# Will this change to a Trainium2 kernel pass its check?

The kernel runs 3 model parts in a row (fnetl, yuan, dsdec) on the 8 cores of one Trainium2 chip. It is written with Tile and Bass and kept as a source tree under src/, which a build step joins into one file. The check builds it, runs it in the instruction-level simulator with the race detector on, and compares the outputs with a reference. The source before the change passes.

## The change

~~~diff
--- a/src/common/setup.py
+++ b/src/common/setup.py
@@ -1,20 +1,14 @@
-from src.common import consts
+from src.common import consts, vectors
 from src.common.arena import Buf
 from src.common.steps import STEP
-from src.common.stream import Load
 from src.common.types import ALU, AXIS_X, BF16, CORES, F32, GROUP, P
 from src.fnetl.config import HALF, TILES
-COLUMNS = [("fnetl_g_a0", 8), ("fnetl_b_a0", 8), ("fnetl_b_m0up", 4), ("yuan_g_a", 16), ("dsdec_cos", 1), ("dsdec_sin", 1)]
 LANDINGS = {"thin0": 4096, "thin1": 4096, "bulk0": 4608, "bulk1": 4608}
-OWN = ("yuan_g_m", 2)
-TOTAL = sum(n for _, n in COLUMNS) + OWN[1]
 def bufs():
     end = STEP["end"]
     return [
         Buf("ident", (P, P), BF16, 0, end),
         Buf("select", (P, len(TILES), HALF), BF16, 0, STEP["norm2.even"]),
-        Buf("vecs", (TOTAL, P), BF16, 0, 0),
-        Buf("cols", (P, TOTAL), F32, 0, end),
         Buf("minus_half", (P, 1), F32, 0, end),
         Buf("ones", (P, P), F32, 0, end),
         *(Buf(f"land.{name}", (P, n), BF16, 0, end, landing=True) for name, n in LANDINGS.items()),
@@ -22,46 +16,18 @@
         Buf("same_token", (P, P), F32, 0, end),
         Buf("mean_of", (CORES, P), F32, 0, end),
     ]
-def loads():
-    out, at = [], 0
-    for name, n in COLUMNS:
-        rotary = name.startswith("dsdec")
-        for i in range(4 if rotary else 1):
-            dst = slice(i * 32, (i + 1) * 32) if rotary else slice(0, P)
-            out.append(
-                Load(
-                    "vecs",
-                    lambda t, at=at, n=n, dst=dst: t[at : at + n, dst],
-                    lambda ins, name=name, w=dst.stop - dst.start: ins[name][:].flatten().rearrange("(k p) -> k p", p=w),
-                    0,
-                )
-            )
-        at += n
-    return out
 def run(k):
     nc = k.nc
     ident = k.sb["ident"]
     consts.identity(nc, ident[:])
     k.ident = ident
+    nc.vector.memset(k.sb["minus_half"][:], -0.5)
     nc.vector.memset(k.sb["ones"][:], 1.0)
     nc.vector.memset(k.sb["one_bf"][:], 1.0)
     nc.vector.memset(k.sb["mean_of"][:], 1.0 / 2048)
+    vectors.selectors(k)
     same_token(k)
-    own_vector(k)
-    nc.vector.memset(k.sb["minus_half"][:], -0.5)
     selections(k)
-    ps = k.ps.flip((0, 1))
-    nc.tensor.transpose(ps[:, :TOTAL], k.sb["vecs"][:, :], ident[:TOTAL, :TOTAL])
-    cols = k.sb["cols"]
-    nc.vector.tensor_copy(cols[:], ps[:, :TOTAL])
-    k.cols, at = {}, 0
-    for name, n in COLUMNS:
-        k.cols[name] = cols[:, at : at + n]
-        at += n
-    k.cols[OWN[0] + " own"] = cols[:, at : at + OWN[1]]
-    for half in range(P // 64):
-        upper = k.cols["dsdec_sin"][half * 64 + 32 : half * 64 + 64, :]
-        nc.vector.tensor_scalar_mul(upper, upper, -1.0)
 def same_token(k):
     nc, same = k.nc, k.sb["same_token"]
     for g in range(P // GROUP):
@@ -72,11 +38,6 @@
             op=ALU.add,
         )
     nc.vector.tensor_scalar_mul(same[:], same[:], 1.0 / 2048)
-def own_vector(k):
-    name, n = OWN
-    pid = k.nc.sync.partition_id()
-    src = k.ins[name][:].rearrange("(k p) -> k p", p=P)
-    k.nc.sync.dma_start(out=k.sb["vecs"][TOTAL - n : TOTAL, :], in_=src[k.bass.ds(pid * n, n), :])
 def selections(k):
     nc, select = k.nc, k.sb["select"]
     nc.vector.memset(select[:], 0.0)
--- /dev/null
+++ b/src/common/vectors.py
@@ -0,0 +1,91 @@
+from dataclasses import dataclass
+from src.common.arena import Buf
+from src.common.steps import STEP
+from src.common.types import BF16, F32, GROUP, P
+@dataclass
+class Row:
+    name: str
+    row: int
+    rows: int = 1
+    at: int = 0
+    cols: int = 1024
+ROWS = [
+    *(Row("fnetl_" + n, i) for i, n in enumerate(("g_a0", "b_a0", "b_m0down", "g_b0", "b_b0"))),
+    Row("yuan_g_m", 32, 4, 0, 512),
+    Row("dsdec_g_a", 64, 4, 0, 512),
+    Row("dsdec_g_m", 64, 4, 512, 512),
+    Row("dsdec_g_c", 96, 1, 0, 512),
+    Row("dsdec_cos", 96, 1, 512, 32),
+    Row("dsdec_sin", 96, 1, 544, 32),
+]
+COLUMNS = [("fnetl_g_a0", 8), ("fnetl_b_a0", 8), ("fnetl_b_m0up", 4), ("yuan_g_a", 16), ("dsdec_cos", 1), ("dsdec_sin", 1)]
+OWN = ("yuan_g_m", 2)
+TOTAL = sum(n for _, n in COLUMNS) + OWN[1]
+def bufs():
+    end = STEP["end"]
+    return [
+        Buf("vrow", (P, 1024), BF16, 0, STEP["norm1"]),
+        Buf("vsel", (P, 5, P), BF16, 0, STEP["norm1"]),
+        Buf("vecs", (TOTAL, P), BF16, 0, STEP["dft"]),
+        Buf("cols", (P, TOTAL), F32, 0, end),
+    ]
+def load(k):
+    nc, vrow, vecs = k.nc, k.sb["vrow"], k.sb["vecs"]
+    at = 0
+    for name, n in COLUMNS:
+        src, dst = k.ins[name][:].flatten(), vecs[at : at + n, :]
+        if name.startswith("dsdec"):
+            dst, src = dst.rearrange("k (c p) -> k c p", p=32), src.partition_broadcast(4).unsqueeze(0)
+        else:
+            src = src.rearrange("(k p) -> k p", p=P)
+        nc.scalar.dma_start(out=dst, in_=src)
+        at += n
+    for r in ROWS:
+        src = k.ins[r.name][:].flatten().rearrange("(k c) -> k c", c=r.cols)
+        nc.scalar.dma_start(out=vrow[r.row : r.row + r.rows, r.at : r.at + r.cols], in_=src)
+def load_own(k):
+    name, n = OWN
+    pid = k.nc.sync.partition_id()
+    src = k.ins[name][:].rearrange("(k p) -> k p", p=P)
+    k.nc.sync.dma_start(out=k.sb["vecs"][TOTAL - n : TOTAL, :], in_=src[k.bass.ds(pid * n, n), :])
+def columns(k):
+    nc, cols = k.nc, k.sb["cols"]
+    ps = k.ps.flip((0, 1))
+    nc.tensor.transpose(ps[:, :TOTAL], k.sb["vecs"][:, :], k.ident[:TOTAL, :TOTAL])
+    nc.vector.tensor_copy(cols[:], ps[:, :TOTAL])
+    k.cols, at = {}, 0
+    for name, n in COLUMNS:
+        k.cols[name] = cols[:, at : at + n]
+        at += n
+    k.cols[OWN[0] + " own"] = cols[:, at : at + OWN[1]]
+    for half in range(P // 64):
+        upper = k.cols["dsdec_sin"][half * 64 + 32 : half * 64 + 64, :]
+        nc.vector.tensor_scalar_mul(upper, upper, -1.0)
+def selectors(k):
+    nc, vsel, ident = k.nc, k.sb["vsel"], k.ident
+    nc.vector.tensor_copy(vsel[:5], ident[:5, :5].unsqueeze(2).to_broadcast([5, 5, P]))
+    for first in (32, 64):
+        rows = slice(first, first + 4)
+        out = vsel[rows, 0, :].rearrange("p (j i) -> p j i", i=GROUP)
+        nc.vector.tensor_copy(out, ident[rows, rows].unsqueeze(2).to_broadcast([4, 4, GROUP]))
+    nc.vector.tensor_copy(vsel[96:97, 0, :], ident[96:97, 96:97].to_broadcast([1, P]))
+def spread(k, out, picks, cols, bank):
+    rows = out.shape[0]
+    ps = k.ps.take(bank, cols=cols.stop - cols.start)
+    for i, (r, pick) in enumerate(picks):
+        lhsT = k.sb["vsel"][r, pick, :rows]
+        k.nc.tensor.matmul(ps[:rows, :], lhsT, k.sb["vrow"][r, cols], start=i == 0, stop=i == len(picks) - 1)
+    k.evac(out, ps[:rows, :])
+def run(k):
+    five = slice(0, 5)
+    for h in range(2):
+        cols = slice(512 * h, 512 * h + 512)
+        for i, pick in enumerate((0, 3, 4)):
+            spread(k, k.sb["f.bc"][:, i, cols], [(five, pick)], cols, 2 + (3 * h + i) % 4)
+        spread(k, k.sb["f.bias"][:, cols], [(five, 1), (five, 2)], cols, 6 + h)
+    spread(k, k.sb["y.gm"][:], [(slice(32, 36), 0)], slice(0, 512), 2)
+    spread(k, k.sb["d.ga"][:], [(slice(64, 68), 0)], slice(0, 512), 3)
+    spread(k, k.sb["d.gm"][:], [(slice(64, 68), 0)], slice(512, 1024), 4)
+    spread(k, k.sb["d.gc"][:], [(slice(96, 97), 0)], slice(0, 512), 5)
+    spread(k, k.sb["d.cs"][:].rearrange("b i f -> b (i f)"), [(slice(96, 97), 0)], slice(512, 576), 6)
+
--- a/src/dsdec/plan.py
+++ b/src/dsdec/plan.py
@@ -24,10 +24,10 @@
         b("wo", (P, HEADS, 2048), BF16, "cache", "mix"),
         b("wgu", (P, 16, 2, 2 * HALF), BF16, "cache", "mlp.last"),
         b("wd", (P, 2, BLOCKS, 2048), BF16, "attend", "mlp.last"),
-        b("ga", (P, 512), BF16, "att.bulk", "query"),
-        b("gm", (P, 512), BF16, "att.bulk", "mix"),
-        b("gc", (SEQS, LAT), BF16, "att.bulk", "attend"),
-        b("cs", (SEQS, 2, 32), BF16, "att.bulk", "attend"),
+        b("ga", (P, 512), BF16, "start", "query"),
+        b("gm", (P, 512), BF16, "start", "mix"),
+        b("gc", (SEQS, LAT), BF16, "start", "attend"),
+        b("cs", (SEQS, 2, 32), BF16, "start", "attend"),
         b("xg", (P, 512), BF16, "query", "mlp.last"),
         b("xT", (P, 4, P), BF16, "query", "mlp.last"),
         b("junk", (P, 512), BF16, "query", "mlp.last"),
@@ -78,16 +78,6 @@
         load(name, lambda t: t[:], lambda ins, name=name: ins["dsdec_w_" + name][:, :, :].rearrange("(k p) h e -> p k (h e)", p=P))
     load("wq", lambda t: t[:], tiles("w_q"))
     load("wkv", lambda t: t[:], tiles("w_kv"))
-    for buf, name in (("ga", "g_a"), ("gm", "g_m")):
-        for j in range(4):
-            load(
-                buf,
-                lambda t, j=j: t[j * 32 : j * 32 + 32, :],
-                lambda ins, j=j, name=name: ins["dsdec_" + name][j * 512 : (j + 1) * 512].partition_broadcast(32),
-            )
-    load("gc", lambda t: t[:], lambda ins: ins["dsdec_g_c"][:].partition_broadcast(SEQS))
-    for i, name in enumerate(("cos", "sin")):
-        load("cs", lambda t, i=i: t[:, i, :], lambda ins, name=name: ins["dsdec_" + name][0].partition_broadcast(SEQS))
     load("wo", lambda t: t[:], tiles("w_o"), "cache")
     for i, name in enumerate(("w_gate", "w_up")):
         load("wgu", lambda t, i=i: t[:, :, i, :], tiles(name), "cache")
--- a/src/fnetl/dft.py
+++ b/src/fnetl/dft.py
@@ -1,8 +1,8 @@
 from src.common.types import F32, P
 from src.fnetl.config import DK, HALF, ROWS, T, TI
 def pads(k):
-    k.nc.gpsimd.memset(k.sb["f.rows"][32:64, :, :], 0.0)
-    k.nc.gpsimd.memset(k.sb["f.xres"][32:64, :], 0.0)
+    k.nc.vector.memset(k.sb["f.rows"][32:64, :, :], 0.0)
+    k.nc.vector.memset(k.sb["f.xres"][32:64, :], 0.0)
 def own_rows(k):
     pid = k.nc.sync.partition_id()
     x = k.ins["fnetl_x"][:, :].rearrange("(r two) d -> two r d", two=2)
--- a/src/fnetl/norm1.py
+++ b/src/fnetl/norm1.py
@@ -28,8 +28,7 @@
     nc, v, bc, res = k.nc, k.sb["f.v"], k.sb["f.bc"], k.sb["f.res"]
     nc.gpsimd.tensor_scalar(res[:], v[:], moments[:, 0:1], rstd, op0=ALU.subtract, op1=ALU.mult)
     nc.gpsimd.tensor_tensor(res[:], res[:], bc[:, 0, :], op=ALU.mult)
-    for i in (1, 2):
-        nc.gpsimd.tensor_tensor(res[:], res[:], bc[:, i, :], op=ALU.add)
+    nc.gpsimd.tensor_tensor(res[:], res[:], k.sb["f.bias"][:], op=ALU.add)
 def send(k, par):
     src = k.sb["f.src1"][:, list(BASE).index(par)]
     k.ex.gather(k.sb["f.x1T." + par][:], src, "R p k t -> S p R k t")
--- a/src/fnetl/norm2.py
+++ b/src/fnetl/norm2.py
@@ -16,8 +16,8 @@
     norms.row_stats(nc, v[own, :], small[own, 20:32].rearrange("p (c s) -> p c s", c=2), moments)
     norms.rsqrt(k, rstd, moments[:, 1:2], EPS)
     norms.normalize(nc, v[own, :], v[own, :], moments, rstd)
-    nc.vector.tensor_tensor(v[own, :], v[own, :], bc[own, 3, :], op=ALU.mult)
-    nc.vector.tensor_tensor(y[own, :], v[own, :], bc[own, 4, :], op=ALU.add)
+    nc.vector.tensor_tensor(v[own, :], v[own, :], bc[own, 1, :], op=ALU.mult)
+    nc.vector.tensor_tensor(y[own, :], v[own, :], bc[own, 2, :], op=ALU.add)
 def landings(nc):
     return {par: nc.dram_tensor("f_out_" + par, [8, HALF, D], BF16) for par in BASE}
 def store(k, par):
--- a/src/fnetl/plan.py
+++ b/src/fnetl/plan.py
@@ -16,7 +16,8 @@
         b("aT", (P, DK, 2 * ROWS), BF16, "dft", "dft"),
         b("cosd", (P, DK, 1024), BF16, "start", "dft"),
         b("sind", (P, DK, 1024), BF16, "start", "dft"),
-        b("bc", (ROWS, 5, 1024), BF16, "start", "norm2.even"),
+        b("bc", (ROWS, 3, 1024), BF16, "start", "norm2.even"),
+        b("bias", (ROWS, 1024), F32, "start", "norm1"),
         b("wup", (P, DK, 512), BF16, "start", "up.even"),
         b("wdn", (P, HK, 1024), BF16, "start", "down.even"),
         b("v", (ROWS, 1024), F32, "norm1", "norm1"),
@@ -59,8 +60,6 @@
                 lambda t, k=k: t[:, k : k + 2, :],
                 lambda ins, k=k, table=table: ins[table][k * P : (k + 2) * P, :].rearrange("(k p) e -> p k e", p=P),
             )
-    for i, name in enumerate(("g_a0", "b_a0", "b_m0down", "g_b0", "b_b0")):
-        load("bc", lambda t, i=i: t[:, i, :], lambda ins, name=name: ins["fnetl_" + name][:].partition_broadcast(ROWS))
     load("wup", lambda t: t[:], lambda ins: ins["fnetl_w_m0up"][:, :].rearrange("(k p) n -> p k n", p=P))
     load("wdn", lambda t: t[:], lambda ins: ins["fnetl_w_m0down"][:, :].rearrange("(k p) n -> p k n", p=P))
     return out
--- a/src/schedule.py
+++ b/src/schedule.py
@@ -1,5 +1,5 @@
 from concourse import bass
-from src.common import exchange, setup
+from src.common import exchange, setup, vectors
 from src.common.kit import Kit
 from src.common.steps import STEP
 from src.dsdec import attend as dsdec_attend
@@ -10,8 +10,8 @@
 from src.yuan import attend, bulk_mlp, bulk_o, prepare, qkv, thin_path
 from src.yuan import plan as yuan_plan
 def run(tc, ins, outs):
-    bufs = setup.bufs() + fnetl_plan.bufs() + yuan_plan.bufs() + dsdec_plan.bufs()
-    loads = setup.loads() + fnetl_plan.loads() + yuan_plan.loads() + dsdec_plan.loads()
+    bufs = setup.bufs() + vectors.bufs() + fnetl_plan.bufs() + yuan_plan.bufs() + dsdec_plan.bufs()
+    loads = fnetl_plan.loads() + yuan_plan.loads() + dsdec_plan.loads()
     with tc.sbuf_pool(name="arena", bufs=1) as sbuf, tc.psum_pool(name="banks", bufs=1) as psum:
         k = Kit(tc, ins, outs, sbuf, psum, bufs, loads)
         k.bass = bass
@@ -20,14 +20,18 @@
         with exchange.opened(tc, landings) as k.ex:
             dft.pads(k)
             k.stream.pump(STEP["start"])
+            vectors.load(k)
+            dft.own_rows(k)
+            vectors.load_own(k)
             setup.run(k)
             fnet(k)
             yuan(k)
             dsdec(k)
 def fnet(k):
-    dft.own_rows(k)
     dft.tables(k)
     dft.positions(k)
+    vectors.columns(k)
+    vectors.run(k)
     norm1.run(k, dft.features(k))
     k.stream.pump(STEP["norm1"])
     for par in ("odd", "even"):
--- a/src/yuan/plan.py
+++ b/src/yuan/plan.py
@@ -29,7 +29,7 @@
         b("wo", (P, HEADS, 2048), BF16, "norm1", "o.bulk"),
         b("wgu", (P, 2 * DK, 2, 2 * HALF), BF16, "norm1", "mlp.bulk"),
         b("wd", (P, 2, BLOCKS, 2048), BF16, "norm1", "mlp.bulk"),
-        b("gm", (P, 512), BF16, "norm1", "mlp.thin"),
+        b("gm", (P, 512), BF16, "start", "mlp.thin"),
         b("part1", (P, 512), BF16, "o.thin", "o.thin"),
         b("recv1", (P, CORES, 512), BF16, "start", "o.thin", on="land.thin0"),
         b("x2", (P, 512), F32, "o.thin", "mlp.thin"),
@@ -68,20 +68,13 @@
     for i, name in enumerate(("w_q", "w_k", "w_v")):
         load("wraw", lambda t, i=i: t[:, :, i, :], tiles(name))
     for i, name in enumerate(("cos", "sin")):
-        for tile, (at, n) in enumerate(TILES):
-            for copy in range(2):
-                load(
-                    "cs",
-                    lambda t, i=i, tile=tile, n=n, copy=copy: t[:n, tile, i, copy * 64 : copy * 64 + 64],
-                    lambda ins, name=name, at=at, n=n: ins["yuan_" + name][at : at + n, :],
-                )
+        load(
+            "cs",
+            lambda t, i=i: t[:, :2, i, :64],
+            lambda ins, name=name: ins["yuan_" + name][: 2 * P, :].rearrange("(t p) f -> p t f", p=P),
+        )
+        load("cs", lambda t, i=i: t[: T - 2 * P, 2, i, :64], lambda ins, name=name: ins["yuan_" + name][2 * P :, :])
     load("wo", lambda t: t[:], tiles("w_o"))
-    for j in range(4):
-        load(
-            "gm",
-            lambda t, j=j: t[j * 32 : j * 32 + 32, :],
-            lambda ins, j=j: ins["yuan_g_m"][j * 512 : (j + 1) * 512].partition_broadcast(32),
-        )
     for i, name in enumerate(("w_gate", "w_up")):
         load("wgu", lambda t, i=i: t[:, :, i, :], tiles(name))
     for u in range(2):
--- a/src/yuan/prepare.py
+++ b/src/yuan/prepare.py
@@ -10,6 +10,8 @@
         nc.vector.scalar_tensor_tensor(w3[:, d, :], high, gain[:, DK + d : DK + d + 1], part, op0=ALU.mult, op1=ALU.add)
 def tables(k):
     nc, cs, csT = k.nc, k.sb["y.cs"], k.sb["y.csT"]
+    for tile, n in ((slice(0, 2), P), (slice(2, 3), T - 2 * P)):
+        nc.gpsimd.tensor_copy(cs[:n, tile, :, 64:], cs[:n, tile, :, :64])
     ps = k.ps.flip((0, 1))
     for i in range(2):
         for tile, (at, n) in enumerate(TILES):
~~~

## Review

The diff moves own_rows ahead of setup.run, adds buffers vrow, vsel and f.bias to the Buf lists that src/schedule.py joins, and moves vecs to vectors.bufs() with a longer step range. How does src/schedule.py order the calls, the buffers and the stream in the source before the change?

~~~text
$ cat -n src/schedule.py | sed -n '1,80p'
1	from concourse import bass
2	from src.common import exchange, setup
3	from src.common.kit import Kit
4	from src.common.steps import STEP
5	from src.dsdec import attend as dsdec_attend
6	from src.dsdec import cache, finish, query
7	from src.dsdec import plan as dsdec_plan
8	from src.fnetl import dft, handover, mlp, norm1, norm2
9	from src.fnetl import plan as fnetl_plan
10	from src.yuan import attend, bulk_mlp, bulk_o, prepare, qkv, thin_path
11	from src.yuan import plan as yuan_plan
12	def run(tc, ins, outs):
13	    bufs = setup.bufs() + fnetl_plan.bufs() + yuan_plan.bufs() + dsdec_plan.bufs()
14	    loads = setup.loads() + fnetl_plan.loads() + yuan_plan.loads() + dsdec_plan.loads()
15	    with tc.sbuf_pool(name="arena", bufs=1) as sbuf, tc.psum_pool(name="banks", bufs=1) as psum:
16	        k = Kit(tc, ins, outs, sbuf, psum, bufs, loads)
17	        k.bass = bass
18	        k.out_landings = {**norm2.landings(k.nc), **bulk_mlp.landings(k.nc)}
19	        landings = k.sb.landings() + [t[:, :, :] for t in k.out_landings.values()]
20	        with exchange.opened(tc, landings) as k.ex:
21	            dft.pads(k)
22	            k.stream.pump(STEP["start"])
23	            setup.run(k)
24	            fnet(k)
25	            yuan(k)
26	            dsdec(k)
27	def fnet(k):
28	    dft.own_rows(k)
29	    dft.tables(k)
30	    dft.positions(k)
31	    norm1.run(k, dft.features(k))
32	    k.stream.pump(STEP["norm1"])
33	    for par in ("odd", "even"):
34	        norm1.send(k, par)
35	        mlp.up(k, par)
36	        mlp.down(k, par)
37	        norm2.run(k, par)
38	        if par == "odd":
39	            handover.send(k)
40	        norm2.store(k, par)
41	def yuan(k):
42	    prepare.fold(k)
43	    prepare.tables(k)
44	    prepare.masks(k)
45	    qkv.run(k)
46	    attend.last_tile(k)
47	    thin_path.project(k)
48	    thin_path.mlp(k, thin_path.attended(k))
49	    k.stream.pump(STEP["att.bulk"])
50	    for tile in (1, 0):
51	        attend.full_tile(k, tile)
52	    bulk_o.project(k)
53	    bulk_o.attended(k)
54	    bulk_mlp.token_norms(k)
55	    bulk_mlp.gate_up(k)
56	    bulk_mlp.down(k)
57	    bulk_mlp.output(k)
58	def dsdec(k):
59	    k.stream.pump(STEP["cache"])
60	    cache.run(k)
61	    query.run(k)
62	    k.stream.pump(STEP["attend"])
63	    dsdec_attend.run(k)
64	    finish.run(k)
~~~

The diff declares vrow, vsel and vecs with Buf from src/common/arena.py and gives vrow and vsel the last step norm1 and vecs the last step dft. How does that file place buffers by first and last step?

~~~text
$ cat -n src/common/arena.py | sed -n '1,80p'
1	from dataclasses import dataclass
2	from concourse import mybir
3	SBUF_BYTES = 212_800
4	ALIGN = 64
5	@dataclass
6	class Buf:
7	    name: str
8	    shape: tuple
9	    dtype: object
10	    born: int
11	    dies: int
12	    landing: bool = False
13	    on: str = ""
14	    offset: int = -1
15	    @property
16	    def bytes(self):
17	        n = mybir.dt.size(self.dtype)
18	        for d in self.shape[1:]:
19	            n *= d
20	        return -(-n // ALIGN) * ALIGN
21	def place(bufs):
22	    placed = []
23	    for b in sorted((b for b in bufs if not b.on), key=lambda b: (b.born, -(b.dies - b.born), -b.bytes)):
24	        rivals = sorted((o for o in placed if o.born <= b.dies and b.born <= o.dies), key=lambda o: o.offset)
25	        at = 0
26	        for o in rivals:
27	            if at + b.bytes <= o.offset:
28	                break
29	            at = max(at, o.offset + o.bytes)
30	        b.offset = at
31	        assert at + b.bytes <= SBUF_BYTES, f"{b.name}: {b.bytes} bytes do not fit at step {b.born} (at {at})"
32	        placed.append(b)
33	    return {b.name: b for b in bufs}
34	class Arena:
35	    def __init__(self, pool, bufs):
36	        self.pool, self.plan, self.live = pool, place(bufs), {}
37	    def open(self, name):
38	        if name not in self.live:
39	            b = self.plan[name]
40	            self.live[name] = self.view(b) if b.on else self.pool.tile(list(b.shape), b.dtype, name=name, tag=name, offset=b.offset)
41	        return self.live[name]
42	    def view(self, b):
43	        base, n = self.open(b.on), 1
44	        for d in b.shape[1:]:
45	            n *= d
46	        flat = base[: b.shape[0], :n]
47	        names = [f"d{i}" for i in range(1, len(b.shape))]
48	        sizes = dict(zip(names[1:], b.shape[2:]))
49	        return flat.rearrange(f"p ({' '.join(names)}) -> p {' '.join(names)}", **sizes)
50	    __getitem__ = open
51	    def landings(self):
52	        return [self.open(b.name)[:] for b in self.plan.values() if b.landing]
~~~

src/schedule.py lines 20 to 31 place own_rows, tables, positions and norm1 after setup.run, and src/common/arena.py lines 23 to 32 share bytes only between disjoint step ranges. The hazards are SBUF capacity at step start and norm1, byte sharing, PSUM banks and queue order. What step ranges and sizes has src/fnetl/plan.py?

~~~text
$ cat -n src/fnetl/plan.py | sed -n '1,68p'
1	from src.common.arena import Buf
2	from src.common.steps import STEP
3	from src.common.stream import Load
4	from src.common.types import BF16, F32, P
5	from src.fnetl.config import BASE, DK, HALF, HK, ROWS, T, TI, TILES, TOKENS
6	X1 = {"odd": "land.bulk0", "even": "land.thin0"}
7	X2 = {"odd": "land.bulk1", "even": "land.thin1"}
8	def bufs():
9	    def b(name, shape, dtype, born, dies, on=""):
10	        return Buf("f." + name, shape, dtype, STEP[born], STEP[dies], on=on)
11	    out = [
12	        b("rows", (ROWS, 2, T), BF16, "start", "dft"),
13	        b("x", (P, TI, 1024), BF16, "start", "dft"),
14	        b("xres", (ROWS, 1024), BF16, "start", "norm1"),
15	        b("tT", (P, TI, 2 * ROWS), BF16, "start", "dft"),
16	        b("aT", (P, DK, 2 * ROWS), BF16, "dft", "dft"),
17	        b("cosd", (P, DK, 1024), BF16, "start", "dft"),
18	        b("sind", (P, DK, 1024), BF16, "start", "dft"),
19	        b("bc", (ROWS, 5, 1024), BF16, "start", "norm2.even"),
20	        b("wup", (P, DK, 512), BF16, "start", "up.even"),
21	        b("wdn", (P, HK, 1024), BF16, "start", "down.even"),
22	        b("v", (ROWS, 1024), F32, "norm1", "norm1"),
23	        b("xhat", (ROWS, 1024), BF16, "norm1", "norm1"),
24	        b("res", (ROWS, 1024), F32, "norm1", "norm2.even"),
25	        b("src1", (P, 2, DK, HALF), BF16, "norm1", "up.even"),
26	        b("small", (P, 64), F32, "norm1", "norm2.even"),
27	        b("over", (P, 200), F32, "norm2.odd", "norm2.odd"),
28	        b("diag", (HALF, HALF), F32, "norm2.odd", "norm2.odd"),
29	    ]
30	    for par in BASE:
31	        out += [
32	            b("x1T." + par, (P, 8, DK, HALF), BF16, "start", "up." + par, on=X1[par]),
33	            b("hT." + par, (P, HK, TOKENS), BF16, "up." + par, "down." + par),
34	            b("part." + par, (P, len(TILES), 1024), BF16, "down." + par, "norm2." + par),
35	            b("recv." + par, (P, len(TILES), 1024), BF16, "start", "norm2." + par, on=X2[par]),
36	            b("v2." + par, (ROWS, 1024), F32, "norm2." + par, "norm2." + par),
37	            b("y." + par, (ROWS, 1024), BF16, "norm2." + par, "norm2." + par),
38	        ]
39	    return out
40	def rows_of(ap, parity):
41	    return ap.rearrange("(r two) d -> two r d", two=2)[parity]
42	def loads():
43	    out = []
44	    def load(buf, dst, src, step="start"):
45	        out.append(Load("f." + buf, dst, src, STEP[step]))
46	    for i, table in enumerate(("fnetl_cos_t", "fnetl_sin_t")):
47	        for par, base in BASE.items():
48	            load(
49	                "rows",
50	                lambda t, base=base, i=i: t[base : base + HALF, i, :],
51	                lambda ins, table=table, par=par: rows_of(ins[table][:, :], 1 if par == "odd" else 0),
52	            )
53	    for i in range(TI):
54	        load("x", lambda t, i=i: t[:, i, :], lambda ins, i=i: ins["fnetl_x"][i * P : (i + 1) * P, :])
55	    for k in range(0, DK, 2):
56	        for buf, table in (("cosd", "fnetl_cos_d"), ("sind", "fnetl_sin_d")):
57	            load(
58	                buf,
59	                lambda t, k=k: t[:, k : k + 2, :],
60	                lambda ins, k=k, table=table: ins[table][k * P : (k + 2) * P, :].rearrange("(k p) e -> p k e", p=P),
61	            )
62	    for i, name in enumerate(("g_a0", "b_a0", "b_m0down", "g_b0", "b_b0")):
63	        load("bc", lambda t, i=i: t[:, i, :], lambda ins, name=name: ins["fnetl_" + name][:].partition_broadcast(ROWS))
64	    load("wup", lambda t: t[:], lambda ins: ins["fnetl_w_m0up"][:, :].rearrange("(k p) n -> p k n", p=P))
65	    load("wdn", lambda t: t[:], lambda ins: ins["fnetl_w_m0down"][:, :].rearrange("(k p) n -> p k n", p=P))
66	    return out
~~~

The diff keeps own_rows and pads in src/fnetl/dft.py but moves the pads to the vector engine and own_rows earlier. Which tiles and banks do own_rows, tables, positions and features use?

~~~text
$ cat -n src/fnetl/dft.py | sed -n '1,75p'
1	from src.common.types import F32, P
2	from src.fnetl.config import DK, HALF, ROWS, T, TI
3	def pads(k):
4	    k.nc.gpsimd.memset(k.sb["f.rows"][32:64, :, :], 0.0)
5	    k.nc.gpsimd.memset(k.sb["f.xres"][32:64, :], 0.0)
6	def own_rows(k):
7	    pid = k.nc.sync.partition_id()
8	    x = k.ins["fnetl_x"][:, :].rearrange("(r two) d -> two r d", two=2)
9	    xres = k.sb["f.xres"]
10	    from_row = k.bass.ds(pid * HALF, HALF)
11	    k.nc.sync.dma_start(out=xres[0:HALF, :], in_=x[1, from_row, :])
12	    k.nc.sync.dma_start(out=xres[64:ROWS, :], in_=x[0, from_row, :])
13	def tables(k):
14	    nc, rows, tT = k.nc, k.sb["f.rows"], k.sb["f.tT"]
15	    for i in range(2):
16	        ps = k.ps.flip((0, 1))
17	        for t in range(TI):
18	            nc.tensor.transpose(ps[:, t * ROWS : (t + 1) * ROWS], rows[:, i, t * P : (t + 1) * P], k.ident[:ROWS, :ROWS])
19	        out = tT[:, :, i * ROWS : (i + 1) * ROWS]
20	        view = ps[:, : TI * ROWS].rearrange("p (t r) -> p t r", t=TI)
21	        if i == 0:
22	            nc.vector.tensor_copy(out, view)
23	        else:
24	            nc.scalar.mul(out, view, -1.0)
25	def positions(k):
26	    nc, x, tT, aT = k.nc, k.sb["f.x"], k.sb["f.tT"], k.sb["f.aT"]
27	    ps = [k.ps.take(b, cols=4 * P) for b in range(2, 6)]
28	    for t in range(TI):
29	        for d in range(DK):
30	            out = ps[d // 2][:, (d % 2) * 256 : (d % 2) * 256 + 2 * ROWS]
31	            first, last = t == 0 and d % 2 == 0, t == TI - 1 and d % 2 == 1
32	            nc.tensor.matmul(out, x[:, t, d * P : (d + 1) * P], tT[:, t, :], start=first, stop=last)
33	    for h in range(4):
34	        view = ps[h][:].rearrange("p (d c) -> p d c", d=2)[:, :, : 2 * ROWS]
35	        k.evac(aT[:, 2 * h : 2 * h + 2, :], view)
36	def features(k):
37	    nc, aT = k.nc, k.sb["f.aT"]
38	    ps = [k.ps.take(b, rows=ROWS) for b in (6, 7)]
39	    for d in range(DK):
40	        for i, table in enumerate((k.sb["f.cosd"], k.sb["f.sind"])):
41	            for h in range(2):
42	                nc.tensor.matmul(
43	                    ps[h][:, :],
44	                    aT[:, d, i * ROWS : (i + 1) * ROWS],
45	                    table[:, d, h * 512 : (h + 1) * 512],
46	                    start=d == 0 and i == 0,
47	                    stop=d == DK - 1 and i == 1,
48	                )
49	    return ps
~~~

The diff replaces two bf16 bias additions of src/fnetl/norm1.py by one f.bias tile. Which engines and tiles stand around that addition?

~~~text
$ cat -n src/fnetl/norm1.py | sed -n '1,60p'
1	from src.common import norms
2	from src.common.types import ALU, F32, P
3	from src.fnetl.config import BASE, DK, EPS, HALF, ROWS
4	def run(k, mixed):
5	    nc, v, xhat, small = k.nc, k.sb["f.v"], k.sb["f.xhat"], k.sb["f.small"]
6	    xres = k.sb["f.xres"]
7	    for h in range(2):
8	        cols = slice(h * 512, (h + 1) * 512)
9	        nc.vector.tensor_tensor(v[:, cols], mixed[h][:, :], xres[:, cols], op=ALU.add)
10	    moments, rstd = small[:ROWS, 0:2], small[:ROWS, 2:3]
11	    stats = small[:ROWS, 4:16].rearrange("p (c s) -> p c s", c=2)
12	    norms.row_stats(nc, v[:], stats, moments)
13	    norms.rsqrt(k, rstd, moments[:, 1:2], EPS)
14	    norms.normalize(nc, xhat[:], v[:], moments, rstd)
15	    turned(k)
16	    residual(k, moments, rstd)
17	def turned(k):
18	    nc, xhat, src = k.nc, k.sb["f.xhat"], k.sb["f.src1"]
19	    ps = k.ps.flip((0, 1))
20	    for d in range(DK):
21	        nc.tensor.transpose(ps[:, d * ROWS : (d + 1) * ROWS], xhat[:, d * P : (d + 1) * P], k.ident[:ROWS, :ROWS])
22	    for i, base in enumerate(BASE.values()):
23	        for d in range(DK):
24	            gain, bias = k.cols["fnetl_g_a0"][:, d : d + 1], k.cols["fnetl_b_a0"][:, d : d + 1]
25	            own = ps[:, d * ROWS + base : d * ROWS + base + HALF]
26	            nc.vector.tensor_scalar(src[:, i, d, :], own, gain, bias, op0=ALU.mult, op1=ALU.add)
27	def residual(k, moments, rstd):
28	    nc, v, bc, res = k.nc, k.sb["f.v"], k.sb["f.bc"], k.sb["f.res"]
29	    nc.gpsimd.tensor_scalar(res[:], v[:], moments[:, 0:1], rstd, op0=ALU.subtract, op1=ALU.mult)
30	    nc.gpsimd.tensor_tensor(res[:], res[:], bc[:, 0, :], op=ALU.mult)
31	    for i in (1, 2):
32	        nc.gpsimd.tensor_tensor(res[:], res[:], bc[:, i, :], op=ALU.add)
33	def send(k, par):
34	    src = k.sb["f.src1"][:, list(BASE).index(par)]
35	    k.ex.gather(k.sb["f.x1T." + par][:], src, "R p k t -> S p R k t")
~~~

The diff calls k.ps.take, k.ps.flip and k.evac, and now holds tiles y.gm, d.ga, d.gm, d.gc, d.cs from step start. Where are these helpers and the readers of bc and the cs tiles in src?

~~~text
$ grep -rnE 'def take|def flip|def evac|ps\.take\(|ps\.flip\(|\.bc"|y\.cs"|\.cs"|\.g[amc]"|k\.cols|\.bias|f\.v"|vecs' src
src/common/kit.py:11:    def evac(self, out, in_, scale=None):
src/common/banks.py:5:    def take(self, bank, cols=512, dtype=F32, rows=P, banks=1):
src/common/banks.py:15:    def flip(self, banks, cols=1024, rows=P):
src/common/setup.py:16:        Buf("vecs", (TOTAL, P), BF16, 0, 0),
src/common/setup.py:33:                    "vecs",
src/common/setup.py:53:    ps = k.ps.flip((0, 1))
src/common/setup.py:54:    nc.tensor.transpose(ps[:, :TOTAL], k.sb["vecs"][:, :], ident[:TOTAL, :TOTAL])
src/common/setup.py:57:    k.cols, at = {}, 0
src/common/setup.py:59:        k.cols[name] = cols[:, at : at + n]
src/common/setup.py:61:    k.cols[OWN[0] + " own"] = cols[:, at : at + OWN[1]]
src/common/setup.py:63:        upper = k.cols["dsdec_sin"][half * 64 + 32 : half * 64 + 64, :]
src/common/setup.py:79:    k.nc.sync.dma_start(out=k.sb["vecs"][TOTAL - n : TOTAL, :], in_=src[k.bass.ds(pid * n, n), :])
src/common/thin_mlp.py:7:    ps = k.ps.take(bank)
src/common/thin_mlp.py:13:    ps = k.ps.flip(banks, cols=3 * 64)
src/common/thin_mlp.py:21:    ps = k.ps.take(bank)
src/common/thin.py:6:    ps = k.ps.flip(banks, cols=512)
src/common/thin.py:34:    ps = k.ps.take(bank, cols=2)
src/fnetl/norm1.py:5:    nc, v, xhat, small = k.nc, k.sb["f.v"], k.sb["f.xhat"], k.sb["f.small"]
src/fnetl/norm1.py:19:    ps = k.ps.flip((0, 1))
src/fnetl/norm1.py:24:            gain, bias = k.cols["fnetl_g_a0"][:, d : d + 1], k.cols["fnetl_b_a0"][:, d : d + 1]
src/fnetl/norm1.py:28:    nc, v, bc, res = k.nc, k.sb["f.v"], k.sb["f.bc"], k.sb["f.res"]
src/fnetl/handover.py:7:    ps = k.ps.flip((0, 1))
src/fnetl/handover.py:16:    ps = k.ps.take(2, cols=HALF)
src/fnetl/mlp.py:9:        bias = k.cols["fnetl_b_m0up"][:, m : m + 1]
src/fnetl/dft.py:16:        ps = k.ps.flip((0, 1))
src/fnetl/dft.py:27:    ps = [k.ps.take(b, cols=4 * P) for b in range(2, 6)]
src/fnetl/dft.py:38:    ps = [k.ps.take(b, rows=ROWS) for b in (6, 7)]
src/dsdec/query.py:13:    nc.vector.tensor_tensor(xg[:], x[:], sb["d.ga"][:], op=ALU.mult)
src/dsdec/query.py:16:    ps = k.ps.take(4, cols=P)
src/dsdec/query.py:23:    flip = k.ps.flip((0, 1), cols=96)
src/dsdec/query.py:27:        ps = k.ps.take(5 + h, rows=32)
src/dsdec/query.py:30:    ps = k.ps.take(7, rows=32, cols=HEADS * ROT)
src/dsdec/newtoken.py:11:    nc.vector.scalar_tensor_tensor(new[:, :LAT], flat[:, :LAT], norm, sb["d.gc"][:], op0=ALU.mult, op1=ALU.mult)
src/dsdec/newtoken.py:22:    ps = k.ps.flip((0, 1), cols=4 * (CC + 1))
src/dsdec/finish.py:7:    ps = k.ps.flip((0, 1), cols=CC * n)
src/dsdec/finish.py:12:        ps = k.ps.take(2 + h, cols=24)
src/dsdec/finish.py:19:    ps = k.ps.take(6)
src/dsdec/finish.py:24:    ps = k.ps.take(7)
src/dsdec/finish.py:27:    nc.vector.tensor_tensor(k.sb["d.xg"][:], ps[:, :], k.sb["d.gm"][:], op=ALU.mult)
src/dsdec/finish.py:38:    ps = k.ps.take(6)
(67 lines in all)
~~~

In src/schedule.py, dft.tables and norm1.run, which transpose, come after own_rows, and src/fnetl/norm1.py reads indices 0 to 2 of f.bc on gpsimd. Which complete source has the bank helper in src/common/?

~~~text
$ grep -rnE . src/common/banks.py
1:from src.common.types import BANK, BF16, F32, P
2:class Banks:
3:    def __init__(self, pool):
4:        self.pool, self.serial, self.turns = pool, 0, {}
5:    def take(self, bank, cols=512, dtype=F32, rows=P, banks=1):
6:        assert cols * (4 if dtype == F32 else 2) <= BANK * banks
7:        self.serial += 1
8:        name = f"ps{bank}_{self.serial}"
9:        return self.pool.tile([rows, cols], dtype, name=name, tag=name, offset=bank * BANK)
10:    def ring(self, *banks):
11:        turn = self.turns[banks] = self.turns.get(banks, -1) + 1
12:        return banks[turn % len(banks)]
13:    def next(self, banks, **kw):
14:        return self.take(self.ring(*banks), **kw)
15:    def flip(self, banks, cols=1024, rows=P):
16:        return self.take(self.ring(*banks), cols=cols, dtype=BF16, rows=rows)
~~~

The previous listing placed take and flip in src/common/banks.py; evac is in src/common/kit.py line 11. What does the stream of src/common/stream.py do for each Load, and on which queue?

~~~text
$ grep -rnE . src/common/stream.py
1:from dataclasses import dataclass
2:@dataclass
3:class Load:
4:    buf: str
5:    dst: object
6:    src: object
7:    step: int
8:class Stream:
9:    def __init__(self, kit, loads):
10:        self.kit, self.loads = kit, list(loads)
11:    def pump(self, step):
12:        nc = self.kit.nc
13:        while self.loads and self.loads[0].step <= step:
14:            load = self.loads.pop(0)
15:            nc.sync.dma_start(out=load.dst(self.kit.sb[load.buf]), in_=load.src(self.kit.ins))
~~~

The schedule opens src/common/exchange.py around the calls that the diff moves. Do its semaphores depend on what pads, own_rows or vectors.load place behind it?

~~~text
$ cat -n src/common/exchange.py | sed -n '1,80p'
1	from contextlib import contextmanager
2	from src.common.types import ALL
3	SEMS = 40
4	class Exchange:
5	    def __init__(self, cc):
6	        self.cc, self.free = cc, list(cc.sems)
7	    def gather(self, dst, src, pattern):
8	        self.send([(dst, src)], repeat=pattern)
9	    def scatter(self, dst, src, pattern):
10	        self.send([(dst, src)], rearrange=pattern)
11	    def send(self, pairs, **pattern):
12	        arrived = self.free.pop(0)
13	        inc = sum(self.cc.remote_dma_broadcast_einops(dst, src, remote_sem=arrived, **pattern) for dst, src in pairs)
14	        self.cc.wait_inc(arrived, inc, acquire=[dst for dst, _ in pairs])
15	@contextmanager
16	def opened(tc, landings):
17	    with tc.collective(replica_groups=ALL, sems=SEMS, shared_outs=landings) as cc:
18	        yield Exchange(cc)
~~~

src/common/banks.py opens a new tile on the given bank at each take, src/common/stream.py issues loads on sync in list order, and src/common/exchange.py shows one wait for each send. Some of the diff's matmuls have operands that start at partitions 32, 64 and 96. Which lib lines limit the base partition of a matmul?

~~~text
$ grep -rnE 'base_partition|tile_position|start_partition.*(96|64)|quadrant' lib/concourse/bass.py
(library or docs, not printed)
~~~

The exchange lines showed no semaphore that the moved calls increment. Capacity stays open: the diff adds vrow, vsel, f.bias and four d tiles to step norm1. Which tiles, sizes and step ranges of src/yuan/plan.py compete at norm1?

~~~text
$ cat -n src/yuan/plan.py | sed -n '1,70p'
1	from src.common.arena import Buf
2	from src.common.steps import STEP
3	from src.common.stream import Load
4	from src.common.types import BF16, CORES, F32, P
5	from src.yuan.config import BULK, DK, HALF, HEADS, SLOT, T, TILES
6	BLOCKS = 3
7	TAIL = HALF - 2 * P
8	def bufs():
9	    def b(name, shape, dtype, born, dies, landing=False, on=""):
10	        return Buf("y." + name, shape, dtype, STEP[born], STEP[dies], landing, on)
11	    return [
12	        b("wraw", (P, 2 * DK, 3, 256), BF16, "norm1", "fold"),
13	        b("w3", (P, DK, 768), BF16, "fold", "qkv"),
14	        b("tmp", (P, 2, 768), F32, "fold", "fold"),
15	        b("cs", (P, 3, 2, P), BF16, "norm1", "fold"),
16	        b("csT", (P, 2, T), F32, "fold", "qkv"),
17	        b("rope", (P, 3, T), F32, "qkv", "qkv"),
18	        b("in", (P, CORES, SLOT // 2), F32, "start", "o.bulk", True),
19	        b("vin", (P, DK, T), BF16, "qkv", "qkv"),
20	        b("qT", (P, HEADS, T), BF16, "qkv", "att.bulk"),
21	        b("kT", (P, HEADS, T), BF16, "qkv", "att.bulk"),
22	        b("v", (P, 3, HEADS * P), BF16, "qkv", "att.bulk"),
23	        b("mask", (P, P + 64), BF16, "fold", "att.bulk"),
24	        b("p", (P, 2, T), F32, "att.thin", "att.bulk"),
25	        b("pn", (P, 2, T), BF16, "att.thin", "att.bulk"),
26	        b("pT", (P, 2, 3 * P), BF16, "att.thin", "att.bulk"),
27	        b("stat", (P, 16), F32, "att.thin", "att.bulk"),
28	        b("mixT", (P, HEADS, T), BF16, "att.thin", "o.bulk"),
29	        b("wo", (P, HEADS, 2048), BF16, "norm1", "o.bulk"),
30	        b("wgu", (P, 2 * DK, 2, 2 * HALF), BF16, "norm1", "mlp.bulk"),
31	        b("wd", (P, 2, BLOCKS, 2048), BF16, "norm1", "mlp.bulk"),
32	        b("gm", (P, 512), BF16, "norm1", "mlp.thin"),
33	        b("part1", (P, 512), BF16, "o.thin", "o.thin"),
34	        b("recv1", (P, CORES, 512), BF16, "start", "o.thin", on="land.thin0"),
35	        b("x2", (P, 512), F32, "o.thin", "mlp.thin"),
36	        b("xg", (P, 512), BF16, "o.thin", "mlp.thin"),
37	        b("xT", (P, 4, P), BF16, "mlp.thin", "mlp.thin"),
38	        b("junk", (P, 512), BF16, "o.thin", "mlp.thin"),
39	        b("small", (P, 8), F32, "o.thin", "mlp.thin"),
40	        b("s", (P, HALF), BF16, "mlp.thin", "mlp.thin"),
41	        b("hid", (P, HALF), BF16, "mlp.thin", "mlp.thin"),
42	        b("hidT", (P, BLOCKS, 64), BF16, "mlp.thin", "mlp.thin"),
43	        b("part2", (P, 512), BF16, "mlp.thin", "mlp.thin"),
44	        b("recv2", (P, CORES, 512), BF16, "start", "mlp.thin", on="land.thin1"),
45	        b("resT", (P, 2, T), BF16, "qkv", "o.bulk"),
46	        b("partb", (P, 16, BULK), BF16, "o.bulk", "o.bulk"),
47	        b("recvb", (P, CORES, 2, BULK), BF16, "start", "o.bulk", on="land.bulk0"),
48	        b("x2T", (P, 2, BULK), F32, "o.bulk", "out.bulk"),
49	        b("x2g", (P, 2, BULK), BF16, "o.bulk", "mlp.bulk"),
50	        b("sq", (P, 2, BULK), BF16, "o.bulk", "o.bulk"),
51	        b("ssrow", (1, BULK), F32, "o.bulk", "mlp.bulk"),
52	        b("ss", (CORES, BULK), F32, "start", "mlp.bulk", True),
53	        b("xall", (P, CORES, 2, BULK), BF16, "start", "mlp.bulk", on="land.bulk1"),
54	        b("r2", (P, BULK), F32, "mlp.bulk", "mlp.bulk"),
55	        b("gs", (P, 2, 2, BULK), F32, "mlp.bulk", "mlp.bulk"),
56	        b("hb", (P, 2 * BLOCKS, BULK), BF16, "mlp.bulk", "mlp.bulk"),
57	        b("partd", (P, 16, BULK), BF16, "mlp.bulk", "out.bulk"),
58	        b("recvd", (P, CORES, 2, BULK), BF16, "start", "out.bulk", on="land.bulk0"),
59	        b("y1T", (P, 2, BULK), BF16, "out.bulk", "out.bulk"),
60	        b("rows", (P, 3, 256), BF16, "out.bulk", "out.bulk"),
61	    ]
62	def loads():
63	    out = []
64	    def load(buf, dst, src, step="norm1"):
65	        out.append(Load("y." + buf, dst, src, STEP[step]))
66	    def tiles(name):
67	        return lambda ins: ins["yuan_" + name][:, :].rearrange("(k p) n -> p k n", p=P)
68	    for i, name in enumerate(("w_q", "w_k", "w_v")):
69	        load("wraw", lambda t, i=i: t[:, :, i, :], tiles(name))
70	    for i, name in enumerate(("cos", "sin")):
~~~

src/yuan/plan.py lines 12 to 32 put wraw, cs, wo, wgu, wd and gm into step norm1; lib/concourse/bass.py matched only descriptive text, so the matmul base of 96 remains open. Which constants (T, TILES, HALF, SLOT, GROUP) and step order decide capacity and the cs slices?

~~~text
$ grep -rnE '^[A-Z][A-Z0-9_, ]* = |^ +"[a-z0-9.]+",$|^STEP|"norm1"[,:]' src
src/common/arena.py:3:SBUF_BYTES = 212_800
src/common/arena.py:4:ALIGN = 64
src/common/setup.py:7:COLUMNS = [("fnetl_g_a0", 8), ("fnetl_b_a0", 8), ("fnetl_b_m0up", 4), ("yuan_g_a", 16), ("dsdec_cos", 1), ("dsdec_sin", 1)]
src/common/setup.py:8:LANDINGS = {"thin0": 4096, "thin1": 4096, "bulk0": 4608, "bulk1": 4608}
src/common/setup.py:9:OWN = ("yuan_g_m", 2)
src/common/setup.py:10:TOTAL = sum(n for _, n in COLUMNS) + OWN[1]
src/common/setup.py:33:                    "vecs",
src/common/steps.py:1:ORDER = """
src/common/steps.py:8:STEP = {name: i for i, name in enumerate(ORDER)}
src/common/thin.py:3:BLOCKS = 4
src/common/thin.py:4:KT = GROUPS * BLOCKS
src/common/exchange.py:3:SEMS = 40
src/common/types.py:2:BF16 = mybir.dt.bfloat16
src/common/types.py:3:F32 = mybir.dt.float32
src/common/types.py:4:ACT = mybir.ActivationFunctionType
src/common/types.py:5:ALU = mybir.AluOpType
src/common/types.py:6:AXIS_X = mybir.AxisListType.X
src/common/types.py:7:CORES = 8
src/common/types.py:8:ALL = [list(range(CORES))]
src/common/types.py:9:SPLIT = ("core_a", "core_b", "hbm")
src/common/types.py:10:P = 128
src/common/types.py:11:BANK = 2048
src/common/types.py:12:THIN = 24
src/common/types.py:13:GROUPS = 4
src/common/types.py:14:GROUP = 32
src/common/norms.py:2:STATS = 6
src/common/norms.py:3:CHUNK = 512
src/build.py:13:SRC = Path(__file__).resolve().parent
src/build.py:14:NAME = (SRC / "NAME").read_text().strip()
src/build.py:15:FUNCS = (ast.FunctionDef, ast.AsyncFunctionDef, ast.Lambda)
src/build.py:16:COMPS = (ast.ListComp, ast.SetComp, ast.DictComp, ast.GeneratorExp)
src/build.py:155:LOADED = {}
src/fnetl/config.py:2:T, D, HID = 640, 1024, 4096
src/fnetl/config.py:3:EPS = 1e-6
src/fnetl/config.py:4:TI = T // 128
src/fnetl/config.py:5:DK = D // 128
src/fnetl/config.py:6:HALF = 40
src/fnetl/config.py:7:BASE = {"odd": 0, "even": 64}
src/fnetl/config.py:8:ROWS = BASE["even"] + HALF
src/fnetl/config.py:9:HK = HID // CORES // 128
(96 lines in all)
~~~

The constants are fnetl T 640, HALF 40, ROWS from BASE, GROUP 32 and BANK 2048, but the printed part does not show the yuan or dsdec constants or the text of ORDER. Open remain exact SBUF capacity, the cs slice sizes, the matmul base of partition 96 and Tile's own waits. Does the check accept the changed kernel?

## Verdict

1. The change loads vectors as compact rows, spreads them by selector matmuls, builds cols after positions, and issues own_rows and the vector loads before setup.run. 2. src/common/stream.py:11-15 issues its list in order on sync, up to the given step; the deleted loads leave that order intact. pads still precedes the stream and own_rows, so the overlapping rows 32 to 39 of xres (HALF 40) keep memset before DMA. 3. Selectors: picks 0, 3, 4 fill bc indices 0, 1, 2; picks 1 and 2 sum into f.bias, replacing the additions of src/fnetl/norm1.py:31-32. All five vsel blocks on rows 0 to 4 are written; the groups at 32 and 64 give 4 times GROUP 32 columns, matching the old 32-row blocks. 4. PSUM: src/common/banks.py:5-9 opens a new tile at each take; positions has evacuated banks 2 to 5 before vectors.run, and features takes 6 and 7 afterwards. Waits at those reopenings likely come from Tile; its code was not read. 5. SBUF: src/common/arena.py:24 shares only disjoint steps. vecs dies at dft after columns, vrow, vsel and f.bias die at norm1 after use. 6. The weightiest risk is capacity at norm1, where vrow, vsel, bias and d tiles join; bc shrinks, and it likely fits. Open: yuan and dsdec sizes, cs tile sizes, base 96. 7. No line read makes a hazard fire, so the kernel likely passes.

Forecast: passes.

## The check

~~~text
tile_stack_fnetl_yuan_dsdec.py: 37 modules, 1441 lines
Relative error of output 0 in the simulator: 2.915e-03
Relative error of output 1 in the simulator: 5.657e-03
Relative error of output 2 in the simulator: 6.458e-03
1 passed
~~~

## What the pass rests on

The check passed, without showing why. The diff keeps vecs until step dft, since vectors.columns now reads it after f.aT, born at dft in src/fnetl/plan.py line 16, is opened. How does the Tile library order two tiles with overlapping offsets, and a use of the older one after the newer opens?

~~~text
$ grep -rnE 'overlap|released|auto.?release|waiting for tile slot' lib/concourse/tile.py
(library or docs, not printed)
~~~

The order of older and newer tiles at one offset may be answered in the pages on Tile. Which lines of docs/ speak of tiles with an explicit offset and of their release?

~~~text
$ grep -rnE 'offset=|overlap|[Dd]eadlock' docs
(library or docs, not printed)
~~~

In docs/, the section on tile offsets of programming-models/02-tile.md says in line 48 that, for tiles placed with offset=, the first write to a tile is held until earlier-written tiles on its bytes have been used for the last time, and in line 62 that the compile ends in a deadlock if a single instruction has its input in one tile and its output in another that shares those bytes. What do lines 46 to 66 add for a read of the older tile that comes later in the program?

~~~text
$ cat -n docs/trainium-docs/programming-models/02-tile.md | sed -n '44,68p'
(library or docs, not printed)
~~~

Whether a vecs range of 0 to 0 puts f.aT on its bytes depends on step numbers. Which names stand in ORDER of src/common/steps.py, and is anything between start and dft?

~~~text
$ cat -n src/common/steps.py | sed -n '1,10p'
1	ORDER = """
2	start dft norm1 up.odd down.odd norm2.odd
3	up.even down.even norm2.even
4	fold qkv att.thin o.thin mlp.thin
5	att.bulk o.bulk mlp.bulk out.bulk
6	cache query attend mix mlp.last end
7	""".split()
8	STEP = {name: i for i, name in enumerate(ORDER)}
~~~

By 02-tile.md line 48, for tiles placed with offset=, the first write of a tile waits for the last use of tiles written earlier on its bytes; ORDER runs start, dft, norm1. With vrow ending at start, it is placed last among step 0 tiles, so f.aT takes the same offset. Does the scheduler then meet a cycle?

The end step norm1 keeps vrow's bytes from f.aT, born at dft. With end 0, place puts vrow on top of the start tiles, and f.aT lands on that same offset. The aT evacuations in dft.positions must then wait for the last spread matmul that reads vrow. The first spread writes bank 2, whose positions tile must first be read by an evacuation into aT. Each waits for the other, so the build should report a deadlock.

~~~diff
--- a/src/common/vectors.py
+++ b/src/common/vectors.py
@@ -24,7 +24,7 @@
 def bufs():
     end = STEP["end"]
     return [
-        Buf("vrow", (P, 1024), BF16, 0, STEP["norm1"]),
+        Buf("vrow", (P, 1024), BF16, 0, 0),
         Buf("vsel", (P, 5, P), BF16, 0, STEP["norm1"]),
         Buf("vecs", (TOTAL, P), BF16, 0, STEP["dft"]),
         Buf("cols", (P, TOTAL), F32, 0, end),
~~~

Deadlock at the build is likely: the scheduler should report the first evacuation into f.aT waiting for vrow's release, and the spread into bank 2 waiting for the positions tile of that bank.

~~~text
tile_stack_fnetl_yuan_dsdec.py: 37 modules, 1441 lines
E   concourse.bass_interp.DeadlockException: Deadlock detected!
E   Tile f.aT_210 (needed by I-255, InstTensorCopy from src/common/kit.py:14) is waiting for a slot of tag 'f.aT' (without tag= or offset=, a tile's tag is its name) of pool 'arena' (bufs=1); live tiles on the bytes of that tag's free slots: vrow_140.
E   Tile ps2_8_266 (needed by I-267, InstMatmult from src/common/vectors.py:77) is waiting for a slot of tag 'ps2_8' (without tag= or offset=, a tile's tag is its name) of pool 'banks' (bufs=1); live tiles on the bytes of that tag's free slots: ps2_3_211.
E   Tile ps3_9_269 (needed by I-270, InstMatmult from src/common/vectors.py:77) is waiting for a slot of tag 'ps3_9' (without tag= or offset=, a tile's tag is its name) of pool 'banks' (bufs=1); live tiles on the bytes of that tag's free slots: ps3_4_212.
E   Tile ps4_10_272 (needed by I-273, InstMatmult from src/common/vectors.py:77) is waiting for a slot of tag 'ps4_10' (without tag= or offset=, a tile's tag is its name) of pool 'banks' (bufs=1); live tiles on the bytes of that tag's free slots: ps4_5_213.
E   Tile ps5_12_280 (needed by I-281, InstMatmult from src/common/vectors.py:77) is waiting for a slot of tag 'ps5_12' (without tag= or offset=, a tile's tag is its name) of pool 'banks' (bufs=1); live tiles on the bytes of that tag's free slots: ps5_6_214.
E   Tile y.wgu_399 (needed by I-400, InstDMACopy from src/common/stream.py:15) is waiting for a slot of tag 'y.wgu' (without tag= or offset=, a tile's tag is its name) of pool 'arena' (bufs=1); live tiles on the bytes of that tag's free slots: f.cosd_126, f.sind_128.
E   Tile d.lat_1008 (needed by I-1009, InstDMACopy from src/common/stream.py:15) is waiting for a slot of tag 'd.lat' (without tag= or offset=, a tile's tag is its name) of pool 'arena' (bufs=1); live tiles on the bytes of that tag's free slots: y.wraw_388.
E   If tiles on the same bytes must be live at the same time, give one of them other bytes, for example with offset= or a larger ring window.
Core 0 deadlocked waiting for tile slot f.aT_210 (space=SB, bytes=425984, tag=Some("f.aT_arena_95")) in I-255
Core 0 deadlocked waiting for tile slot f.aT_210 (space=SB, bytes=425984, tag=Some("f.aT_arena_95")) in I-256
Core 0 deadlocked waiting for tile slot f.aT_210 (space=SB, bytes=425984, tag=Some("f.aT_arena_95")) in I-257
Core 0 deadlocked waiting for tile slot ps2_8_266 (space=PSUM, bytes=262144, tag=Some("ps2_8_banks_98")) in I-267
Core 0 deadlocked waiting for tile slot ps3_9_269 (space=PSUM, bytes=262144, tag=Some("ps3_9_banks_98")) in I-270
Core 0 deadlocked waiting for tile slot ps4_10_272 (space=PSUM, bytes=262144, tag=Some("ps4_10_banks_98")) in I-273
Core 0 deadlocked waiting for tile slot ps5_12_280 (space=PSUM, bytes=262144, tag=Some("ps5_12_banks_98")) in I-281
Core 0 deadlocked waiting for tile slot f.aT_210 (space=SB, bytes=425984, tag=Some("f.aT_arena_95")) in I-258
Core 0 deadlocked waiting for tile slot y.wgu_399 (space=SB, bytes=5636096, tag=Some("y.wgu_arena_95")) in I-400
Core 0 deadlocked waiting for tile slot y.wgu_399 (space=SB, bytes=5636096, tag=Some("y.wgu_arena_95")) in I-401
Core 0 deadlocked waiting for tile slot d.lat_1008 (space=SB, bytes=3145728, tag=Some("d.lat_arena_95")) in I-1009
Core 0 deadlocked waiting for tile slot d.lat_1008 (space=SB, bytes=3145728, tag=Some("d.lat_arena_95")) in I-1010
Core 0 deadlocked waiting for tile slot d.lat_1008 (space=SB, bytes=3145728, tag=Some("d.lat_arena_95")) in I-1011
(cores stuck: [0]; every core's waits and its program are in check.log)
1 failed
~~~

## Why

The change passes with vrow in src/common/vectors.py held from step 0 to norm1: place in src/common/arena.py separates buffers whose step ranges meet, so f.aT, born at dft, stays off its bytes. With only vrow's last step set to 0, Tile's scheduler stopped the build: f.aT, written in dft.positions, waited for vrow, which vectors.run reads later, while spread's tiles on banks 2 to 5 waited for the positions tiles there, which are evacuated into f.aT. The runs do not isolate the end steps of vecs, vsel and f.bias, the selector matmuls or the SBUF total. Here a startup tile read before f.aT's first write (vecs before the change), or read later but kept off f.aT's bytes (vrow as passed), held; vrow read later on shared bytes failed.

Read before the verdict: src/schedule.py:1-80, src/common/arena.py:1-80, src/fnetl/plan.py:1-68, src/fnetl/dft.py:1-75, src/fnetl/norm1.py:1-60, src/common/exchange.py:1-80, src/yuan/plan.py:1-70.
